# Will this change to a Trainium2 kernel pass its check?

The kernel runs 3 model parts in a row (loftr, wavlm, wan) on the 8 cores of one Trainium2 chip. It is written with Tile and Bass and kept as a source tree under src/, which a build step joins into one file. The check builds it, runs it in the instruction-level simulator with the race detector on, and compares the outputs with a reference. The source before the change passes.

## The change

~~~diff
--- a/src/loftr/load.py
+++ b/src/loftr/load.py
@@ -2,10 +2,12 @@
 from src.common.own import own_tokens
 from src.common.stream import Load
 from src.loftr.config import ROW_BIASES, TILES
-LOADS = [Load("loftr." + name) for name in ("w_k", "w_q", "w_v", "w_o")] + [Load("loftr.w_mup", gate="loftr.qkv"), Load("loftr.w_mdown", gate="loftr.mix")]
+LOADS = [Load("loftr." + name) for name in ("w_k", "w_q", "w_v:0", "w_v:1", "w_o")] + [Load("loftr.w_mup", gate="loftr.qkv"), Load("loftr.w_mdown", gate="loftr.mix")]
 def rows(k, batch):
-    k.live["loftr.x"] = x = k.sbuf("loftr.x")
-    for i in range(TILES):
+    if "loftr.x" not in k.live:
+        k.live["loftr.x"] = k.sbuf("loftr.x")
+    x = k.live["loftr.x"]
+    for i in range(0, 3) if batch.queue is k.nc.sync else range(3, TILES):
         batch.add(x, x[i::TILES, :], k.ins["loftr_x"][own_tokens(k.pids[batch.queue], i), :])
 def small(k, batch):
     nc, t = k.nc, k.live
--- a/src/loftr/plan.py
+++ b/src/loftr/plan.py
@@ -4,7 +4,8 @@
 BUFS = [
     Buf("loftr.w_q", (6, D), BF16, "start", "loftr.qkv"),
     Buf("loftr.w_k", (6, D), BF16, "start", "loftr.qkv"),
-    Buf("loftr.w_v", (6, D), BF16, "start", "loftr.qkv"),
+    Buf("loftr.w_v:0", (3, D), BF16, "start", "loftr.qkv"),
+    Buf("loftr.w_v:1", (3, D), BF16, "start", "loftr.qkv"),
     Buf("loftr.w_o", (6, D), BF16, "start", "loftr.out"),
     Buf("loftr.w_mup", (6, HIDDEN), BF16, "start", "loftr.up"),
     Buf("loftr.w_mdown", (12, D), BF16, "start", "loftr.down"),
--- a/src/loftr/qkv.py
+++ b/src/loftr/qkv.py
@@ -32,11 +32,18 @@
     into = qk[:, 0:6, :].rearrange("p k (j n t) -> p k j n t", j=16, n=2)
     for n, name in ((1, "k"), (0, "q")):
         elu_plus_one(k, columns(k, name), k.vectors["loftr_b_" + name], into[:, :, :, n, :])
-    for lo in (0, 384):
-        ps = k.psum([TOKENS, 384])
-        bias = row_bias(k, t["loftr.rows"], 3, ROW_BIASES.index("loftr_b_v"), lo, lo + 384, TOKENS)
-        accumulate(nc, ps[:], [bias] + [(t["loftr.hT"][:, i, :], t["loftr.w_v"][:, i, lo : lo + 384]) for i in range(6)])
-        nc.scalar.copy(v[:, lo // 128 : lo // 128 + 3, :], ps[:].rearrange("p (k c) -> p k c", k=3))
+    banks = [k.psum([TOKENS, 384]) for _ in range(2)]
+    for step in range(2):
+        w = t[f"loftr.w_v:{step}"]
+        for n, ps in enumerate(banks):
+            lo = 384 * n
+            pairs = [(t["loftr.hT"][:, 3 * step + i, :], w[:, i, lo : lo + 384]) for i in range(3)]
+            if step == 0:
+                pairs.insert(0, row_bias(k, t["loftr.rows"], 3, ROW_BIASES.index("loftr_b_v"), lo, lo + 384, TOKENS))
+            accumulate(nc, ps[:], pairs, start=step == 0, stop=step == 1)
+            if step:
+                out, src = v[:, 3 * n : 3 * n + 3, :], ps[:].rearrange("p (k c) -> p k c", k=3)
+                nc.vector.tensor_copy(out, src) if n else nc.scalar.copy(out, src)
     k.exchange.send(0, SWAP_COLUMNS, qk[:])
     k.exchange.send(1, dict(rearrange="R (j t) S c -> S (R j) t c"), v[:], sizes=dict(t=5, j=16))
     k.exchange.close()
--- a/src/schedule.py
+++ b/src/schedule.py
@@ -41,8 +41,8 @@
     k.vectors.turn("later")
 WORK = {
     "start": (
-        batch("rows", "sync", loftr_load.rows), batch("first", "scalar", ident, vectors_of("first"), loftr_load.small),
-        tables(LOGS), load("loftr.w_k", "loftr.w_q", "loftr.w_v", "loftr.w_o"),
+        batch("rows", "sync", loftr_load.rows), batch("first", "scalar", loftr_load.rows, ident, vectors_of("first"), loftr_load.small),
+        tables(LOGS), load("loftr.w_k", "loftr.w_q", "loftr.w_v:0", "loftr.w_v:1", "loftr.w_o"),
         batch("later", "sync", vectors_of("later"), wavlm_load.small, other_tables, wan_load.small, wavlm_load.positions),
         opened("loftr.qkv"), fill(4),
     ),
--- a/src/wavlm/attention.py
+++ b/src/wavlm/attention.py
@@ -3,47 +3,48 @@
 from src.common.softmax import Softmax
 from src.common.types import BF16
 from src.common.warm import NS
+HEADS = (slice(0, 64), slice(64, 128))
 class Attention:
     def __init__(self, k):
-        self.k, self.mix, self.soft = k, k.sbuf("wavlm.mix"), Softmax(k, 2, "wavlm_soft")
+        self.k, self.mix, self.soft = k, k.sbuf("wavlm.mix"), Softmax(k, 1, "wavlm_soft")
         self.ps, self.p, self.total, self.turned, self.pT = {}, {}, {}, {}, {}
     def scores(self, u):
-        k, t, (b, i) = self.k, self.k.live, divmod(u, 2)
-        self.ps[u] = ps = k.psum([128, 2, 2, 128])
-        k.nc.tensor.matmul(ps[:], k.consts.flip, t["wavlm.pos"][:, i, :, :].rearrange("p h (t m) -> p h t m", t=2), start=True, stop=False)
-        keys = t["wavlm.kp"][:].rearrange("p h (m t) -> p h t m", t=4)[:, :, 2 * b : 2 * b + 2, :]
-        k.nc.tensor.matmul(ps[:], t["wavlm.qT"][:, u::4], keys, start=False, stop=True)
+        k, t, (tile, head) = self.k, self.k.live, divmod(u, 2)
+        b, i = divmod(tile, 2)
+        self.ps[u] = ps = k.psum([128, 1, 2, 128])
+        pos = t["wavlm.pos"][:, i, head, :].rearrange("p (t m) -> p t m", t=2)
+        k.nc.tensor.matmul(ps[:, 0, :, :], k.consts.flip, pos, start=True, stop=False)
+        keys = t["wavlm.kp"][:, head, :].rearrange("p (m t) -> p t m", t=4)[:, 2 * b : 2 * b + 2, :]
+        k.nc.tensor.matmul(ps[:, 0, :, :], t["wavlm.qT"][:, tile::4], keys, start=False, stop=True)
     def exponents(self, u):
         self.p[u] = self.k.sbuf("wavlm.p")
         self.total[u] = self.soft.exponents(self.p[u], self.ps.pop(u)[:].rearrange("p h t m -> p h (t m)"))
     def turn(self, u):
-        k, (b, i) = self.k, divmod(u, 2)
-        p = self.p.pop(u)
+        k, p = self.k, self.p.pop(u)
         self.soft.divide(p, self.total.pop(u))
-        turned = k.psum([128, 2, 2, 128], BF16)
+        self.turned[u] = turned = k.psum([128, 2, 128], BF16)
         for key in range(2):
-            for head in range(2):
-                k.nc.tensor.transpose(turned[:, key, head, :], p[:, head, key * 128 : (key + 1) * 128], k.consts.ident)
-        if i == 0:
-            self.pT[b] = k.sbuf("wavlm.pT")
-        self.turned[u] = turned
+            k.nc.tensor.transpose(turned[:, key, :], p[:, 0, key * 128 : (key + 1) * 128], k.consts.ident)
         k.warm.fill(NS)
     def copy(self, u):
-        b, i = divmod(u, 2)
-        self.k.nc.scalar.copy(self.pT[b][:, :, :, i, :], self.turned.pop(u)[:])
+        k, (tile, head) = self.k, divmod(u, 2)
+        b, i = divmod(tile, 2)
+        if i == 0:
+            self.pT[b, head] = k.sbuf("wavlm.pT")
+        k.nc.scalar.copy(self.pT[b, head][:, :, i, :], self.turned.pop(u)[:])
     def values(self, u):
-        k, (b, i) = self.k, divmod(u, 2)
+        k, (tile, head) = self.k, divmod(u, 2)
+        b, i = divmod(tile, 2)
         if i == 0:
             return
-        ps, pT = k.psum([128, 2, 256]), self.pT.pop(b)
+        ps, pT, p = k.psum([128, 256]), self.pT.pop((b, head)), HEADS[head]
         for key in range(2):
-            k.nc.tensor.matmul(ps[:], k.live["wavlm.v"][:, 2 * b + key, :], pT[:, key, :, :, :], start=key == 0, stop=key == 1)
-        for head, p in ((0, slice(0, 64)), (1, slice(64, 128))):
-            out = self.mix[p, :, :].rearrange("p s (j t) -> p t (s j)", t=4)[:, 2 * b : 2 * b + 2, :]
-            k.nc.vector.tensor_copy(out, ps[p, head, :].rearrange("p (i m) -> p i m", i=2))
+            k.nc.tensor.matmul(ps[p, :], k.live["wavlm.v"][:, 2 * b + key, p], pT[:, key, :, :], start=key == 0, stop=key == 1)
+        out = self.mix[p, :, :].rearrange("p s (j t) -> p t (s j)", t=4)[:, 2 * b : 2 * b + 2, :]
+        k.nc.vector.tensor_copy(out, ps[p, :].rearrange("p (i m) -> p i m", i=2))
 def attend(k):
     a = Attention(k)
-    pipelined(4, (0, a.scores), (1, a.exponents), (2, a.turn), (2, a.copy), (3, a.values))
+    pipelined(8, (0, a.scores), (1, a.exponents), (2, a.turn), (3, a.copy), (4, a.values))
     k.exchange.send(0, SWAP_COLUMNS, a.mix[:])
     k.exchange.close()
 
--- a/src/wavlm/plan.py
+++ b/src/wavlm/plan.py
@@ -17,8 +17,8 @@
     Buf("wavlm.qT", (512,), BF16, "wavlm.qkv", "wavlm.attn"),
     Buf("wavlm.kp", (2, 512), BF16, "start", "wavlm.attn"),
     Buf("wavlm.v", (4, 128), BF16, "wavlm.qkv", "wavlm.attn"),
-    Buf("wavlm.p", (2, 256), BF16, "wavlm.attn", "wavlm.attn", bufs=2),
-    Buf("wavlm.pT", (2, 2, 2, 128), BF16, "wavlm.attn", "wavlm.attn", bufs=2),
+    Buf("wavlm.p", (1, 256), BF16, "wavlm.attn", "wavlm.attn", bufs=4),
+    Buf("wavlm.pT", (2, 2, 128), BF16, "wavlm.attn", "wavlm.attn", bufs=4),
     Buf("wavlm.mix", (8, TOKENS), BF16, "wavlm.attn", "wavlm.gather"),
     Buf("wavlm.mix_all", (8, TOKENS), BF16, "loftr.down", "wavlm.out"),
     Buf("wavlm.z", (HALF,), F32, "wavlm.out", "wavlm.gather"),
~~~

## Review

The diff splits loftr.w_v into two Load entries and makes loftr_load.rows run in two batches, on sync and scalar, through names in src/schedule.py. In which order does the start work in src/schedule.py run, and what fills or orders the loads before loftr.qkv?

~~~text
$ cat -n src/schedule.py | sed -n '1,80p'
1	from concourse import mybir
2	from src.common import consts, vectors, warm
3	from src.common.kernel import Kernel
4	from src.common.stages import STAGES
5	from src.loftr import attention, load as loftr_load, mlp, plan as loftr_plan, qkv
6	from src.wan import attention as wan_attention, cross, enter, fold, load as wan_load, memory, mlp as wan_mlp, mod
7	from src.wan import out as wan_out, plan as wan_plan, qkv as wan_qkv, rope
8	from src.wavlm import attention as wavlm_attention, load as wavlm_load, mlp as wavlm_mlp, out as wavlm_out
9	from src.wavlm import plan as wavlm_plan, qkv as wavlm_qkv
10	PLAN = [*consts.BUFS, *warm.BUFS, *vectors.BUFS, *loftr_plan.BUFS, *wavlm_plan.BUFS, *wan_plan.BUFS]
11	LOADS = [*loftr_load.LOADS, *wavlm_load.LOADS, *wan_load.LOADS]
12	EXCHANGES = {**loftr_plan.EXCHANGES, **wavlm_plan.EXCHANGES, **wan_plan.EXCHANGES}
13	ORDERED = {getattr(mybir.EngineType, e) for e in ("SP", "PE", "DVE", "Activation")}
14	def load(*names):
15	    return lambda k: k.stream.issue(*names)
16	def opened(name):
17	    return lambda k: k.exchange.open(name)
18	def fill(us):
19	    return lambda k: k.warm.fill(int(us * 1000))
20	def tables(set_name):
21	    return lambda k: k.nc.scalar.preload_act_table_set(set_name)
22	LOGS, EXPS, GELU = "natural_log_exp_and_others", "exp_and_others", "gelu_apprx_tanh_and_others"
23	def batch(name, queue, *adders, gate=""):
24	    def issue(k):
25	        b = k.batch(getattr(k.nc, queue), name)
26	        for add in adders:
27	            add(k, b)
28	        b.issue(gate)
29	    return issue
30	def fold_of(name):
31	    return lambda k: fold.weights(k, name)
32	def close(k):
33	    k.exchange.close()
34	def ident(k, b):
35	    k.consts.add_first(b)
36	def other_tables(k, b):
37	    k.consts.add_later(b)
38	def vectors_of(bank):
39	    return lambda k, b: k.vectors.add(bank, b)
40	def turn_vectors(k):
41	    k.vectors.turn("later")
42	WORK = {
43	    "start": (
44	        batch("rows", "sync", loftr_load.rows), batch("first", "scalar", ident, vectors_of("first"), loftr_load.small),
45	        tables(LOGS), load("loftr.w_k", "loftr.w_q", "loftr.w_v", "loftr.w_o"),
46	        batch("later", "sync", vectors_of("later"), wavlm_load.small, other_tables, wan_load.small, wavlm_load.positions),
47	        opened("loftr.qkv"), fill(4),
48	    ),
49	    "loftr.norm": (qkv.norm,),
50	    "loftr.qkv": (
51	        qkv.qkv, opened("loftr.mix"), load("loftr.w_mup"), fill(3),
52	    ),
53	    "loftr.attn": (
54	        attention.attend, load("loftr.w_mdown", "wavlm.w_q", "wavlm.w_k", "wavlm.w_v", "wavlm.w_o"),
55	        batch("gains", "sync", wavlm_load.gains), opened("loftr.y"), fill(4),
56	    ),
57	    "loftr.out": (mlp.out_projection, fill(1)),
58	    "loftr.up": (tables(GELU), mlp.up),
59	    "loftr.down": (mlp.down, tables(LOGS), opened("wavlm.mix"), turn_vectors, rope.tables, fill(1.5)),
60	    "wavlm.qkv": (load("wavlm.w_up", "wavlm.w_down", "wan.w_mod"), wavlm_out.load_residual, wavlm_qkv.qkv),
61	    "wavlm.attn": (
62	        wavlm_attention.attend, batch("memory", "sync", wan_load.memory, gate="wavlm.mix"), load("wan.w_ck"),
63	        opened("wavlm.h2"), fill(3),
64	    ),
65	    "wavlm.out": (wavlm_out.out_projection,),
66	    "wavlm.gather": (
67	        wavlm_out.gather_rows, close, load("wan.w_k", "wan.w_q", "wan.w_v"), mlp.output, opened("wavlm.parts"),
68	        wavlm_out.residual_rows, tables(EXPS), mod.modulation, tables(GELU), fill(3),
69	    ),
70	    "wavlm.mlp": (wavlm_mlp.mlp, mod.send, close, opened("wan.x"), tables(LOGS)),
71	    "wan.mod": (load("wan.w_o:0"), memory.columns, memory.keys),
72	    "wan.memory": (),
73	    "wavlm.reduce": (wavlm_mlp.reduce, fill(0.5)),
74	    "wavlm.end": (),
75	    "wan.x": (fold.round_bias, mod.gains, enter.enter, load("wan.w_cv", "wan.w_o:1"), opened("wan.stats")),
76	    "wan.values": (fold.biases, fold_of("k"), fold_of("q")),
77	    "wan.qk": (
78	        wan_qkv.rows_copy, wan_qkv.queries_keys, rope.send_stats, close, opened("wan.mix"), load("wan.w_cq:0", "wan.w_cq:1"), enter.residual,
79	    ),
80	    "wan.v": (fold_of("v"), lambda k: rope.turn(k, "k"), lambda k: rope.turn(k, "q"), lambda k: wan_qkv.values(k, (0, 1, 2))),
~~~

Line 44 issues the rows batch on sync and then the first batch on scalar, and line 45 hands four loads to k.stream.issue; where batches wait was not shown. The diff's import line names src/common/stream.py as the home of Load. How does it count loads and pick buffers and queues?

~~~text
$ cat -n src/common/stream.py | sed -n '1,75p'
1	import re
2	from dataclasses import dataclass
3	from src.common.order import after
4	from src.common.own import own_heads
5	from src.common.types import PART
6	RING = 8
7	PIECE = 1536
8	@dataclass(frozen=True)
9	class Load:
10	    buf: str
11	    own: int = 0
12	    rows: int = PART
13	    gate: str = ""
14	class Batch:
15	    def __init__(self, k, queue, name):
16	        self.k, self.queue, self.name, self.items, self.tiles = k, queue, name, [], []
17	    def add(self, tile, out, src):
18	        self.items.append((out, src))
19	        if not any(tile is t for t in self.tiles):
20	            self.tiles.append(tile)
21	    def issue(self, gate=""):
22	        k = self.k
23	        sem = k.tc.alloc_semaphore("batch_" + self.name)
24	        with k.tc.tile_critical(name="batch_" + self.name, done={(sem, 16 * len(self.items)): self.tiles}) as section:
25	            for out, src in self.items:
26	                self.queue.dma_start(out=out, in_=src).then_inc(sem, 16)
27	        if gate:
28	            after(k.tc, section, k.exchange.arrived[gate], "the exchange has the DMA engines to itself")
29	class Stream:
30	    def __init__(self, k, loads):
31	        self.k, self.loads, self.count = k, {load.buf: load for load in loads}, 0
32	        self.ring = [k.tc.alloc_semaphore(f"stream{i}") for i in range(RING)]
33	    def issue(self, *names):
34	        for name in names:
35	            self._issue(self.loads.pop(name))
36	    def _issue(self, load):
37	        k = self.k
38	        sem, self.count = self.ring[self.count % RING], self.count + 1
39	        k.live[load.buf] = tile = k.sbuf(load.buf)
40	        name, _, half = load.buf.partition(":")
41	        src = k.ins[name.replace(".", "_")].rearrange("(k p) n -> p k n", p=load.rows)
42	        if half:
43	            n = src.shape[1] // 2
44	            src = src[:, n * int(half) : n * int(half) + n, :]
45	        if load.own:
46	            src = src[:, :, own_heads(k.pid, load.own)]
47	        n = -(-src.shape[2] // PIECE)
48	        width = src.shape[2] // n
49	        with k.tc.tile_critical(name="load_" + re.sub(r"\W", "_", load.buf), done={(sem, 16 * n): [tile]}) as section:
50	            for lo in range(0, n * width, width):
51	                at = slice(lo, lo + width)
52	                k.nc.sync.dma_start(out=tile[0 : load.rows, :, at], in_=src[:, :, at]).then_inc(sem, 16)
53	        if load.gate:
54	            after(k.tc, section, k.exchange.arrived[load.gate], "the exchange has the DMA engines to itself")
~~~

src/common/stream.py lines 36-52 take one of eight ring semaphores per load and declare 16 times n on it; batches use their own semaphore, and two may now list loftr.x. The diff builds Softmax(k, 1, "wavlm_soft"). What tiles does Softmax hold, how many buffers do they have, and what do exponents and divide write?

~~~text
$ cat -n src/common/softmax.py | sed -n '1,40p'
1	from src.common.types import ACT, AX
2	class Softmax:
3	    def __init__(self, k, heads, name):
4	        self.k, self.heads, self.name = k, heads, name
5	    def exponents(self, p, scores, scale=1.0):
6	        k, nc, rows = self.k, self.k.nc, scores.shape[0]
7	        top, total = k.small(self.name + "_top", [rows, self.heads]), k.small(self.name + "_sum", [rows, self.heads])
8	        nc.vector.reduce_max(top[:], scores, axis=AX.X, negate=True)
9	        if not isinstance(scale, float):
10	            nc.vector.tensor_scalar_mul(top[:], top[:], scale)
11	        for h in range(self.heads):
12	            at = slice(h, h + 1)
13	            nc.scalar.activation(p[:, h, :], scores[:, h, :], ACT.Exp, bias=top[:, at], scale=scale, accum_out=total[:, at])
14	        return total
15	    def divide(self, p, total):
16	        nc = self.k.nc
17	        nc.vector.reciprocal(total[:], total[:])
18	        for h in range(self.heads):
19	            nc.vector.tensor_scalar_mul(p[:, h, :], p[:, h, :], total[:, h : h + 1])
~~~

Lines 7-19 take two k.small tiles per unit, sized by heads, and Softmax sets no buffer count, so the first part is shown and the count is not. src/schedule.py line 3 imports Kernel from src.common.kernel. How does it define k.small, k.psum, k.sbuf, k.pids and k.batch?

~~~text
$ cat -n src/common/kernel.py | sed -n '1,80p'
1	from src.common.arena import Arena
2	from src.common.consts import Consts
3	from src.common.exchange import Exchange
4	from src.common.pipe import Pipe
5	from src.common.stream import Batch, Stream
6	from src.common.types import F32
7	from src.common.vectors import Vectors
8	from src.common.warm import Warm
9	class Kernel:
10	    def __init__(self, tc, ins, outs, pool, psum, scratch, bufs, loads, exchanges):
11	        self.tc, self.nc, self.ins, self.outs = tc, tc.nc, ins, outs
12	        self.arena = Arena(tc, pool, psum, bufs)
13	        self.scratch = scratch
14	        self.sbuf, self.psum = self.arena.sbuf, self.arena.psum
15	        self.live = self.arena.live
16	        self.pids = {q: q.partition_id() for q in (self.nc.sync, self.nc.scalar)}
17	        self.pid = self.pids[self.nc.sync]
18	        self.exchange = Exchange(self, exchanges)
19	        self.stream = Stream(self, loads)
20	        self.vectors = Vectors(self)
21	        self.consts = Consts(self)
22	        self.warm = Warm(self)
23	        self._pipe_sets = []
24	    def small(self, name, shape, dtype=F32):
25	        return self.scratch.tile(shape, dtype, name=name, tag=name)
26	    def pipe_semaphores(self):
27	        if not self._pipe_sets:
28	            self._pipe_sets = [[self.tc.alloc_semaphore(f"pipe{i}_{e}") for e in ("pe", "dve", "act")] for i in range(Pipe.SETS)]
29	        self._pipe_sets.append(self._pipe_sets.pop(0))
30	        return self._pipe_sets[-1]
31	    def batch(self, queue, name):
32	        return Batch(self, queue, name)
~~~

Line 16 gives k.pids for sync and scalar, so the queue key exists, and line 25 leaves the k.small buffer count to the scratch pool, opened elsewhere. Line 12 builds Arena from src/common/arena.py. How does it place several buffers of one name and size a PSUM tile?

~~~text
$ cat -n src/common/arena.py | sed -n '1,75p'
1	import re
2	from dataclasses import dataclass
3	from src.common.stages import at
4	from src.common.types import BF16, F32, PART
5	SBUF_BYTES = 209_000
6	BANK = 2048
7	@dataclass(frozen=True)
8	class Buf:
9	    name: str
10	    shape: tuple
11	    dtype: object
12	    first: str
13	    last: str
14	    bufs: int = 1
15	    rows: int = PART
16	    @property
17	    def bytes(self):
18	        n = 4 if self.dtype == F32 else 2
19	        for d in self.shape:
20	            n *= d
21	        return -(-n // 32) * 32
22	    def meets(self, other):
23	        return at(self.first) <= at(other.last) and at(other.first) <= at(self.last)
24	def place(bufs):
25	    placed = []
26	    for b in sorted(bufs, key=lambda b: (-b.bytes * b.bufs, b.name)):
27	        size, low = b.bytes * b.bufs, 0
28	        for start, end, _ in sorted((s, e, o.name) for s, e, o in placed if b.meets(o)):
29	            if start - low >= size:
30	                break
31	            low = max(low, end)
32	        placed.append((low, low + size, b))
33	    top = max(e for _, e, _ in placed)
34	    assert top <= SBUF_BYTES, f"the plan needs {top} bytes of a partition"
35	    return {b.name: s for s, _, b in placed}, top
36	class Live(dict):
37	    def __init__(self, bufs):
38	        super().__init__()
39	        self.bufs, self.stage = bufs, "start"
40	    def __getitem__(self, name):
41	        b = self.bufs.get(name)
42	        assert b is None or at(b.first) <= at(self.stage) <= at(b.last), f"{name} in {self.stage}: planned for {b.first} ... {b.last}"
43	        return super().__getitem__(name)
44	class Arena:
45	    def __init__(self, tc, pool, psum, bufs):
46	        self.tc, self.pool, self.banks = tc, pool, psum
47	        self.bufs = {b.name: b for b in bufs}
48	        assert len(self.bufs) == len(bufs), "two buffers of one name"
49	        self.offsets, self.top = place(bufs)
50	        self.live = Live(self.bufs)
51	    def sbuf(self, name, rows=None):
52	        b = self.bufs[name]
53	        assert at(b.first) <= at(self.live.stage) <= at(b.last), f"{name} taken in {self.live.stage}: planned for {b.first} ... {b.last}"
54	        shape = [rows or b.rows, *b.shape]
55	        return self.pool.tile(shape, b.dtype, name=re.sub(r"\W", "_", name), tag=name, bufs=b.bufs, offset=self.offsets[name])
56	    def psum(self, shape, dtype=F32, kind="one"):
57	        return self.banks.tile(shape, dtype, name="ps_" + kind, tag=kind, **KINDS[kind])
58	KINDS = {"one": dict(offset=0, bufs=7), "warm": dict(offset=7 * BANK, bufs=1)}
~~~

Lines 55-58 place each name at its planned offset and give PSUM tag one seven buffers; line 42 checks only stages. Open hazards: loftr.x under two done semaphores, the ring shifted by the extra load, and the half-partition matmul. Where does lib/concourse define tile_critical?

~~~text
$ grep -rnE 'done\b.*(sem|critical|tile)|def tile_critical' lib/concourse
(library or docs, not printed)
~~~

The grep pointed to lib/concourse/tile_rust.pyi line 849 for tile_critical, without its text. It decides the loftr.x and ring hazards. What do lines 845-920 say of done?

~~~text
$ cat -n lib/concourse/tile_rust.pyi | sed -n '845,924p'
(library or docs, not printed)
~~~

The stub gives only the signature, done as a map from semaphore and value to access patterns, and does not show how two sections on one tile combine. docs/ may state it. Which pages describe tile_critical and done, for tiles with several writing sections and for one semaphore used by several sections?

~~~text
$ grep -rnE 'tile_critical|done=|`done`' docs
(library or docs, not printed)
~~~

The grep pointed to docs/trainium-docs/programming-models/02-tile.md lines 118-160; line 147 says values count from a section's entry and sections may share a semaphore. What do lines 114-172 say of a tile written by two sections, and of a shared semaphore whose earlier section is still in flight?

~~~text
$ cat -n docs/trainium-docs/programming-models/02-tile.md | sed -n '114,174p'
(library or docs, not printed)
~~~

Lines 147-157 settle it for sections with done=: values count from the section's entry, later code that depends on a body's use of a listed tile waits for its value, and a core's own increments of a listed semaphore are held back while the count of the section before is still open. That leaves PSUM: the diff drops 2048-byte tiles of tag one. What shapes share k.psum, and where are accumulate, pipelined, the pools and matmuls defined?

~~~text
$ grep -rnE 'psum\(\[|def accumulate|def pipelined|tile_pool|\.matmul\(' src
src/wan/cross.py:27:    scale, ps = k.small("wan_cq_scale", [128, 1]), k.psum([128, 2])
src/wan/cross.py:28:    nc.tensor.matmul(ps[:], k.consts.pair_mean, sums[:], start=True, stop=True)
src/wan/cross.py:42:        self.ps[u] = ps = self.k.psum([128, 1, 256])
src/wan/cross.py:44:            self.k.nc.tensor.matmul(ps[p, 0, :], column(self.k.live["wan.cqT"], slot), self.keys[:, head, :], start=True, stop=True)
src/wan/cross.py:59:            self.out[c] = k.psum([128, 3, 128])
src/wan/mlp.py:13:    banks = [k.psum([HTILE, 512]) for _ in range(HTILES)]
src/wan/mlp.py:49:        ps, tmp, own = k.psum([128, 384]), k.sbuf("wan.last"), slice(384 * c, 384 * c + 384)
src/wan/rope.py:9:        ps = k.psum([128, 4, 128], BF16)
src/wan/rope.py:23:        ps, t1, t2 = k.psum([128, 512]), k.sbuf("wan.t1"), k.sbuf("wan.t2")
src/wan/rope.py:24:        nc.tensor.matmul(ps[:], k.consts.turn, src[:, h, :], start=True, stop=True)
src/wan/rope.py:31:    rq, ps, ones = t["wan.rq"], k.psum([128, 512]), k.consts.ones32
src/wan/rope.py:32:    nc.tensor.matmul(ps[:], ones[0:6, :], t["wan.stat_k_all"][0:6, :], start=True, stop=True)
src/wan/rope.py:33:    columns = k.psum([128, 4])
src/wan/rope.py:35:        nc.tensor.matmul(columns[:, i : i + 1], t["wan.stat_q_all"][0:6, i * 128 : (i + 1) * 128], ones[0:6, 0:1], start=True, stop=True)
src/wan/mod.py:12:    ps = k.psum([128, 9])
src/wan/mod.py:15:            nc.tensor.matmul(ps[:, m : m + 1], w[:, i, m * 128 : (m + 1) * 128], silu[:, i : i + 1], start=i == 0, stop=i == TILES - 1)
src/wan/mod.py:34:            ps = k.psum([128, 3, 128])
src/wan/mod.py:40:                        nc.tensor.matmul(ps[p, n, :], lhs, k.consts.ident, start=part is high, stop=part is low)
src/wan/fold.py:17:    ps = k.psum([128, 4])
src/wan/fold.py:22:                nc.tensor.matmul(ps[:, at], t["wan.w_" + name][:, i, h * 128 : (h + 1) * 128], m[:, i : i + 1], start=i == 0, stop=i == TILES - 1)
src/wan/fold.py:24:    ps = k.psum([1, 256])
src/wan/fold.py:26:        nc.tensor.matmul(ps[:], m[:, i : i + 1], t["wan.w_v"][:, i, :], start=i == 0, stop=i == TILES - 1)
src/wan/memory.py:10:        ps = k.psum([128, 2, 2, 128], BF16)
src/wan/memory.py:22:        ps = k.psum([128, MEMORY])
src/wan/memory.py:26:    ps = k.psum([1, MEMORY])
src/wan/memory.py:34:        ps = k.psum([128, 256])
src/wan/memory.py:39:    ck, rk, ps = t["wan.ck"], k.sbuf("wan.crk"), k.psum([128, MEMORY])
src/wan/memory.py:40:    nc.tensor.matmul(ps[:], k.consts.ones32[0:6, :], t["wan.cstat_all"][0:6, :], start=True, stop=True)
src/wan/attention.py:13:        self.ps[u] = ps = k.psum([128, 1, 512])
src/wan/attention.py:14:        k.nc.tensor.matmul(ps[:, 0, :], t["wan.qT"][:, h, i * 128 : (i + 1) * 128], t["wan.kT"][:, h, :], start=True, stop=True)
src/wan/attention.py:21:        turned = k.psum([128, 4, 128], BF16)
src/wan/attention.py:36:        ps, pT = k.psum([128, 512]), self.pT.pop(h)
src/wan/qkv.py:18:            ps, at = k.psum([128, 512]), slice(h, h + 1)
src/wan/qkv.py:25:    ps = k.psum([1, 512])
src/wan/qkv.py:34:        ps = k.psum([128, 256])
src/wan/out.py:15:        self.ps = [k.psum([128, 384]), k.psum([128, 384])]
src/wavlm/mlp.py:38:    z, parts, rows, ps = k.sbuf("wavlm.z2"), t["wavlm.parts"], t["wavlm.rows"], k.psum([128, HALF])
src/wavlm/attention.py:12:        self.ps[u] = ps = k.psum([128, 2, 2, 128])
src/wavlm/attention.py:13:        k.nc.tensor.matmul(ps[:], k.consts.flip, t["wavlm.pos"][:, i, :, :].rearrange("p h (t m) -> p h t m", t=2), start=True, stop=False)
src/wavlm/attention.py:15:        k.nc.tensor.matmul(ps[:], t["wavlm.qT"][:, u::4], keys, start=False, stop=True)
(69 lines in all)
~~~

src/wan/rope.py line 23 and src/wan/attention.py line 36 still take 2048-byte PSUM tiles, and src/wan/cross.py line 44 writes ps[p, 0, :]; accumulate, pipelined and the pools stayed hidden. How do those two functions treat start, stop and lags, and how many scratch buffers exist?

~~~text
$ grep -rnE 'def accumulate|def pipelined|start and|start=start|stop and|stop=stop|scratch|lag\b|tick|delay|, work in|range\(units|range\(count|range\(n \+|TILES = |TILES, |_top"|matmul\(ps, ' src
src/wan/config.py:3:TILES = 12
src/wan/config.py:7:HIDDEN, HTILE, HTILES = 560, 112, 5
src/wan/mlp.py:6:from src.wan.config import HALF, HTILE, HTILES, N_ROWS, ROW_BIASES, TOKENS
src/wan/plan.py:3:from src.wan.config import D, HALF, HIDDEN, HTILES, MEMORY, TILES, TOKENS
src/wan/plan.py:5:    Buf("wan.w_mod", (TILES, 1152), BF16, "wavlm.qkv", "wavlm.gather"),
src/wan/plan.py:6:    Buf("wan.w_ck", (TILES, 256), BF16, "wavlm.attn", "wan.values"),
src/wan/plan.py:7:    Buf("wan.w_cv", (TILES, 256), BF16, "wavlm.gather", "wan.attn"),
src/wan/plan.py:8:    Buf("wan.w_q", (TILES, 256), BF16, "wavlm.attn", "wan.values"),
src/wan/plan.py:9:    Buf("wan.w_k", (TILES, 256), BF16, "wavlm.attn", "wan.values"),
src/wan/plan.py:10:    Buf("wan.w_v", (TILES, 256), BF16, "wavlm.gather", "wan.v"),
src/wan/plan.py:17:    Buf("wan.w_up", (TILES, HIDDEN), BF16, "wan.gates", "wan.up"),
src/wan/plan.py:18:    Buf("wan.w_down", (HTILES, D), BF16, "wan.gates", "wan.down"),
src/wan/plan.py:28:    Buf("wan.memT", (TILES, MEMORY), BF16, "wavlm.attn", "wan.attn"),
src/wan/plan.py:91:    Buf("wan.hid", (HTILES, 512), BF16, "wan.up", "wan.down"),
src/wan/mod.py:4:from src.wan.config import TILES, TOKENS
src/wan/mod.py:23:        k.live[f"wan.gain{i}"] = gain = k.scratch.tile([128, TILES], F32, name=f"wan_gain{i}", tag=f"wan_gain{i}", bufs=1)
src/wan/memory.py:9:    for i in range(0, TILES, 2):
src/wan/out.py:6:from src.wan.config import EPS, HALF, N_ROWS, ROW_BIASES, TILES, TOKENS
src/schedule.py:97:        tc.sbuf_pool(name="scratch", bufs=2) as scratch,
src/schedule.py:101:        k = Kernel(tc, ins, outs, pool, psum, scratch, PLAN, LOADS, EXCHANGES)
src/common/halves.py:12:            k.nc.tensor.matmul(ps[p, :], left[h], right[h], start=i == 0 and bias is not None, stop=stop and i == len(pairs) - 1)
src/common/linear.py:1:def accumulate(nc, out, pairs, start=True, stop=True):
src/common/linear.py:4:        one = nc.tensor.matmul(out, lhsT, rhs, start=start and i == 0, stop=stop and i == last)
src/common/softmax.py:7:        top, total = k.small(self.name + "_top", [rows, self.heads]), k.small(self.name + "_sum", [rows, self.heads])
src/common/pipeline.py:1:def pipelined(n, *steps):
src/common/pipeline.py:2:    for i in range(n + max(lag for lag, _ in steps)):
src/common/pipeline.py:3:        for lag, fn in steps:
src/common/pipeline.py:4:            if 0 <= i - lag < n:
src/common/pipeline.py:5:                fn(i - lag)
src/common/kernel.py:10:    def __init__(self, tc, ins, outs, pool, psum, scratch, bufs, loads, exchanges):
src/common/kernel.py:13:        self.scratch = scratch
src/common/kernel.py:25:        return self.scratch.tile(shape, dtype, name=name, tag=name)
src/loftr/config.py:3:TILES = 5
src/loftr/plan.py:3:from src.loftr.config import D, HIDDEN, TILES, TOKENS
src/loftr/plan.py:22:    Buf("loftr.v_in", (TILES, 128), BF16, "start", "loftr.attn"),
src/loftr/plan.py:23:    Buf("loftr.s", (2, TILES, 128, TILES), BF16, "loftr.attn", "loftr.attn"),
src/loftr/plan.py:34:    Buf("loftr.y_all", (TILES, D), BF16, "loftr.qkv", "wavlm.gather"),
src/loftr/load.py:9:        batch.add(x, x[i::TILES, :], k.ins["loftr_x"][own_tokens(k.pids[batch.queue], i), :])
src/loftr/qkv.py:6:from src.loftr.config import D, EPS, ROW_BIASES, TILES, TOKENS
~~~

src/common/pipeline.py lines 2-5 run steps by lag in listed order; src/common/linear.py line 4 honours start, and the last stop; scratch has two buffers at src/schedule.py line 97. How do lines 81-125 of src/schedule.py open pool and PSUM, keep ORDERED engines in order, and check leftover loads?

~~~text
$ cat -n src/schedule.py | sed -n '81,125p'
81	    "wan.rope": (rope.apply_rms, lambda k: wan_qkv.values(k, (3,))),
82	    "wan.attn": (wan_attention.attend, memory.scale_keys, memory.values),
83	    "wan.gates": (memory.send, close, load("wan.w_co:0", "wan.w_co:1", "wan.w_up", "wan.w_down"), opened("wan.h2"), mod.gates),
84	    "wan.out": (wan_out.out_projection, fill(1)),
85	    "wan.queries": (cross.queries, wan_out.out_residual, fill(1)),
86	    "wan.cross": (cross.cross,),
87	    "wan.crossout": (wan_out.cross_out, fill(0.5)),
88	    "wan.gather": (wan_out.gather_rows, enter.send_output, close, opened("wan.parts"), tables(GELU), fill(4)),
89	    "wan.up": (wavlm_mlp.output, wan_mlp.up),
90	    "wan.down": (wan_mlp.down, opened("wan.y"), fill(4)),
91	    "wan.reduce": (wan_mlp.reduce,),
92	    "wan.end": (wan_mlp.output,),
93	}
94	def run(tc, ins, outs):
95	    with (
96	        tc.sbuf_pool(name="arena", bufs=1) as pool,
97	        tc.sbuf_pool(name="scratch", bufs=2) as scratch,
98	        tc.psum_pool(name="banks", bufs=1) as psum,
99	        tc.manual_schedule(engines=ORDERED),
100	    ):
101	        k = Kernel(tc, ins, outs, pool, psum, scratch, PLAN, LOADS, EXCHANGES)
102	        for stage in STAGES:
103	            k.live.stage = stage
104	            with tc.nc.named_scope(stage):
105	                for work in WORK[stage]:
106	                    work(k)
~~~

Lines 97-106 give scratch two buffers and run the work in traced order under manual_schedule; they show no check of leftover loads. The load, ring and softmax hazards close on lines read; the arena's top and the half-partition write into PSUM stay partly open. Does the changed kernel build, run free of races and match the reference?

## Verdict

1. The change splits loftr.w_v and the loftr.x batch, interleaves two V banks, and runs wavlm attention per head.
2. loftr.x: TILES is 5, so the row groups x[i::5] with i from 0 to 2 go to sync and those with i 3 and 4 to scalar. src/common/stream.py lines 23-26 give each batch its own semaphore and list the tile. By the Tile page, with done=, later code that depends on a body's use of a listed tile waits for its value. Closed.
3. Ring: the extra load shifts later loads on eight semaphores (lines 37-38). By the Tile page, with done=, values count from the section's entry, and a core's own increments of a listed semaphore are held back while the count of the section before is still open, so no wait is met early. Line 52 puts these loads on sync, so such a hold waits for an earlier load of that queue. Closed.
4. V: src/common/linear.py line 4 honours start; step 0 opens each bank, step 1 continues with the matching weight half.
5. Attention: src/common/pipeline.py runs at most three PSUM allocations per tick, against seven buffers; readers follow one tick later or at once. Softmax totals live from lag 1 to lag 2, within two scratch buffers. pT has four allocations for four buffers. 2048-byte tiles remain in src/wan, so the largest tile of the tag keeps its size.
6. ps[p, :] resembles src/common/halves.py line 12, which alone does not prove it; open, low risk. The arena's top (src/common/arena.py line 34) was not recomputed: open and the heaviest risk, but byte totals are unchanged, so it likely fits.

Forecast: passes.

## The check

~~~text
tile_stack_loftr_wavlm_wan.py: 46 modules, 1694 lines
Relative error of output 0 in the simulator: 3.023e-03
Relative error of output 1 in the simulator: 8.205e-03
Relative error of output 2 in the simulator: 7.869e-03
1 passed
~~~

## What the pass rests on

The check passed with relative errors 3.023e-03, 8.205e-03 and 7.869e-03, so the build, the races and the values hold. In both batches the done map lists loftr.x. What in src/loftr/qkv.py reads loftr.x first?

~~~text
$ cat -n src/loftr/qkv.py | sed -n '1,50p'
1	from src.common.exchange import SWAP_COLUMNS
2	from src.common.linear import accumulate, row_bias
3	from src.common.norm import layer_stats, normalize
4	from src.common.transpose import columns_with_gain, rows_to_columns
5	from src.common.types import ACT, ALU
6	from src.loftr.config import D, EPS, ROW_BIASES, TILES, TOKENS
7	def norm(k):
8	    t = k.live
9	    xn, t["loftr.hT"] = k.sbuf("loftr.xn"), k.sbuf("loftr.hT")
10	    mean, rstd = layer_stats(k, t["loftr.x"], TOKENS, D, EPS, "ln80")
11	    normalize(k, xn[:], t["loftr.x"][:], mean, rstd)
12	    k.vectors.turn("first")
13	    gain, bias = k.vectors["loftr_g_a"], k.vectors["loftr_b_a"]
14	    rows_to_columns(k, xn, TOKENS, 6, columns_with_gain(k, t["loftr.hT"], gain, bias), per=3)
15	def columns(k, name):
16	    w, hT, ps = k.live["loftr.w_" + name], k.live["loftr.hT"], k.psum([128, 6, TOKENS])
17	    for m in range(6):
18	        accumulate(k.nc, ps[:, m, :], [(w[:, i, m * 128 : (m + 1) * 128], hT[:, i, :]) for i in range(6)])
19	    return ps
20	def elu_plus_one(k, ps, bias, out):
21	    nc = k.nc
22	    z, e, r = k.sbuf("loftr.z"), k.sbuf("loftr.e"), k.sbuf("loftr.r")
23	    nc.vector.tensor_tensor(z[:], ps[:], bias.unsqueeze(2).to_broadcast([128, 6, TOKENS]), ALU.add)
24	    nc.vector.tensor_scalar_min(e[:], z[:], 0.0)
25	    nc.scalar.activation(r[:], z[:], ACT.Relu)
26	    nc.scalar.activation(e[:], e[:], ACT.Exp)
27	    split = [x[:].rearrange("p k (j t) -> p k j t", t=TILES) for x in (r, e)]
28	    nc.vector.tensor_tensor(out, *split, ALU.add)
29	def qkv(k):
30	    nc, t = k.nc, k.live
31	    qk, v = t["loftr.qk"], t["loftr.v"]
32	    into = qk[:, 0:6, :].rearrange("p k (j n t) -> p k j n t", j=16, n=2)
33	    for n, name in ((1, "k"), (0, "q")):
34	        elu_plus_one(k, columns(k, name), k.vectors["loftr_b_" + name], into[:, :, :, n, :])
35	    banks = [k.psum([TOKENS, 384]) for _ in range(2)]
36	    for step in range(2):
37	        w = t[f"loftr.w_v:{step}"]
38	        for n, ps in enumerate(banks):
39	            lo = 384 * n
40	            pairs = [(t["loftr.hT"][:, 3 * step + i, :], w[:, i, lo : lo + 384]) for i in range(3)]
41	            if step == 0:
42	                pairs.insert(0, row_bias(k, t["loftr.rows"], 3, ROW_BIASES.index("loftr_b_v"), lo, lo + 384, TOKENS))
43	            accumulate(nc, ps[:], pairs, start=step == 0, stop=step == 1)
44	            if step:
45	                out, src = v[:, 3 * n : 3 * n + 3, :], ps[:].rearrange("p (k c) -> p k c", k=3)
46	                nc.vector.tensor_copy(out, src) if n else nc.scalar.copy(out, src)
47	    k.exchange.send(0, SWAP_COLUMNS, qk[:])
48	    k.exchange.send(1, dict(rearrange="R (j t) S c -> S (R j) t c"), v[:], sizes=dict(t=5, j=16))
49	    k.exchange.close()
~~~

The source of loftr.x is in src/loftr/load.py, which the diff edits. In the first batch one done value covers row groups 3 and 4 and the other tiles alike. Which tiles do rows and small add there, and through which calls?

~~~text
$ cat -n src/loftr/load.py | sed -n '1,30p'
1	from src.common.consts import causal_table
2	from src.common.own import own_tokens
3	from src.common.stream import Load
4	from src.loftr.config import ROW_BIASES, TILES
5	LOADS = [Load("loftr." + name) for name in ("w_k", "w_q", "w_v:0", "w_v:1", "w_o")] + [Load("loftr.w_mup", gate="loftr.qkv"), Load("loftr.w_mdown", gate="loftr.mix")]
6	def rows(k, batch):
7	    if "loftr.x" not in k.live:
8	        k.live["loftr.x"] = k.sbuf("loftr.x")
9	    x = k.live["loftr.x"]
10	    for i in range(0, 3) if batch.queue is k.nc.sync else range(3, TILES):
11	        batch.add(x, x[i::TILES, :], k.ins["loftr_x"][own_tokens(k.pids[batch.queue], i), :])
12	def small(k, batch):
13	    nc, t = k.nc, k.live
14	    t["loftr.rows"], t["loftr.causal"] = rows, mask = k.sbuf("loftr.rows"), k.sbuf("loftr.causal")
15	    for i, name in enumerate(ROW_BIASES):
16	        batch.add(rows, rows[i : i + 1, :], k.ins[name].rearrange("(o c) -> o c", o=1))
17	    batch.add(mask, mask[:], nc.inline_tensor(causal_table(), name="loftr_causal")[:, :])
18	    t["loftr.qk"], t["loftr.v"] = k.sbuf("loftr.qk"), k.sbuf("loftr.v")
19	    for tile in (t["loftr.qk"], t["loftr.v"]):
20	        nc.gpsimd.memset(tile[:], 0.0)
~~~

Line 10 of src/loftr/qkv.py hands loftr.x to layer_stats, so its engine was not shown; lines 15-17 of src/loftr/load.py add loftr.rows and loftr.causal. The per-head attention instead rests on the wavlm.pT buffer count, because two heads' tiles are open together. What does one buffer do to the kernel?

The diff opens one wavlm.pT tile per head and pair of query tiles. By src/common/pipeline.py, copy(0) takes the tile of head 0 and copy(1) that of head 1, before copy(2) fills the second half of the first and values(2) reads it. So two must be live, and the buffer count guards that. With one buffer, copy(1) needs the slot that values(2) frees, while copy(2), which values(2) needs, stands behind copy(1) on the scalar engine in the traced order. The kernel should fail with a deadlock on the tile slot at the build.

~~~diff
--- a/src/wavlm/plan.py
+++ b/src/wavlm/plan.py
@@ -18,7 +18,7 @@
     Buf("wavlm.kp", (2, 512), BF16, "start", "wavlm.attn"),
     Buf("wavlm.v", (4, 128), BF16, "wavlm.qkv", "wavlm.attn"),
     Buf("wavlm.p", (1, 256), BF16, "wavlm.attn", "wavlm.attn", bufs=4),
-    Buf("wavlm.pT", (2, 2, 128), BF16, "wavlm.attn", "wavlm.attn", bufs=4),
+    Buf("wavlm.pT", (2, 2, 128), BF16, "wavlm.attn", "wavlm.attn", bufs=1),
     Buf("wavlm.mix", (8, TOKENS), BF16, "wavlm.attn", "wavlm.gather"),
     Buf("wavlm.mix_all", (8, TOKENS), BF16, "loftr.down", "wavlm.out"),
     Buf("wavlm.z", (HALF,), F32, "wavlm.out", "wavlm.gather"),
~~~

Tile's scheduler should report that it waits for a wavlm.pT tile slot, because copy(1) needs the slot before values(2) has released it; likely no core reaches the simulator.

~~~text
tile_stack_loftr_wavlm_wan.py: 46 modules, 1694 lines
E   concourse.bass_interp.DeadlockException: Deadlock detected!
E   Tile wavlm_pT_929 (needed by I-930, InstTensorCopy from src/wavlm/attention.py:34) is waiting for a slot of tag 'wavlm.pT' of pool 'arena' (bufs=1); all of that tag's slots are held by wavlm_pT_913.
E   If the tiles on a line above must be live at the same time, raise bufs= for their tag or give some of them another tag.
E   If tiles on the same bytes must be live at the same time, give one of them other bytes, for example with offset= or a larger ring window.
Core 0 deadlocked waiting for tile slot wavlm_pT_929 (space=SB, bytes=131072, tag=Some("wavlm.pT_arena_95")) in I-930
(cores stuck: [0]; every core's waits and its program are in check.log)
1 failed
~~~

## Why

In src/wavlm/attention.py, copy(0) opens a wavlm.pT tile for head 0 and copy(1) one for head 1, before copy(2) completes the first and values(2) reads it. The copies keep their traced order on the scalar engine, so copy(2) stands behind copy(1). With four buffers the check passed. With bufs=1 and nothing else changed, Tile's scheduler stopped at the build: wavlm_pT_929, needed by the copy at line 34, waited for the slot held by wavlm_pT_913. The runs do not isolate the loftr.x batches, the split loftr.w_v or the interleaved PSUM banks.

In these runs, the kernel passed where wavlm.pT had at least as many buffers as tiles its pipeline keeps open together, two before and after the change, and deadlocked where it had one.

Read before the verdict: src/schedule.py:1-80, src/common/stream.py:1-75, src/common/softmax.py:1-40, src/common/kernel.py:1-80, src/common/arena.py:1-75, lib/concourse/tile_rust.pyi:845-924, docs/trainium-docs/programming-models/02-tile.md:114-174, src/schedule.py:81-125.
